# Will this change to a Trainium2 kernel pass its check?

The kernel runs 3 model parts in a row (pe, gru, lumina) on the 8 cores of one Trainium2 chip. It is written with Tile and Bass and kept as a source tree under src/, which a build step joins into one file. The check builds it, runs it in the instruction-level simulator with the race detector on, and compares the outputs with a reference. The source before the change passes.

## The change

~~~diff
--- a/src/common/norm.py
+++ b/src/common/norm.py
@@ -43,10 +43,10 @@
     k.act.after(k.dve, m)
     marks = [(line, affine(k, line, out[:, i], c[:, i], gain(i), bias(i))) for i, line in ((i, (k.dve, k.act)[i % 2]) for i in range(chunks))]
     return marks[-2:]
-def short_norm(k, x_mark, x, xb, c, sq, ln, rstd, chunks, n, width, eps, banks, out, gain, bias, idle):
-    nc, sb = k.nc, k.sb
-    wide = lambda column: column.unsqueeze(2).broadcast_to([P, chunks, n])
-    row = lambda ap: ap.unsqueeze(1).broadcast_to([P, chunks, n])
+def short_norm(k, x_mark, x, xb, c, sq, ln, rstd, chunks, n, width, eps, banks, out, gain, bias, idle, follow):
+    nc, sb, half = k.nc, k.sb, chunks // 2
+    wide = lambda column: column.unsqueeze(2).broadcast_to([P, column.shape[1], n])
+    row = lambda ap, count=chunks: ap.unsqueeze(1).broadcast_to([P, count, n])
     total = sums(k, [(xb[:, i], k.dve, x_mark - 1) for i in range(chunks)], banks[0], n)
     idle(0)
     k.dve.after(k.pe, total)
@@ -60,6 +60,7 @@
     k.dve.after(k.act, squared)
     k.dve.chain(nc.vector.tensor_mul(c, c, wide(gain)))
     k.dve.after(k.act, m)
-    k.dve.chain(nc.vector.tensor_mul(c, c, row(rstd)))
-    return k.dve.mark(nc.vector.tensor_add(out, c, wide(bias)))
+    for i, part in enumerate((slice(0, half), slice(half, chunks))):
+        k.dve.chain(nc.vector.tensor_mul(c[:, part], c[:, part], row(rstd, half)))
+        follow(i, k.dve.mark(nc.vector.tensor_add(out[:, part], c[:, part], wide(bias[:, part]))))
 
--- a/src/lumina/mlp.py
+++ b/src/lumina/mlp.py
@@ -6,13 +6,13 @@
 def hidden(k):
     nc, sb = k.nc, k.sb
     silu, hid = {}, {}
-    k.x.arrived(k.pe, "h2")
     for key in ("l_gate", "l_up"):
         k.stream.wait(k.pe, key)
     for j in range(HC):
         gate, up = sb.bank(BANKS_GATE[j % 2])[:, 0:TOKENS], sb.bank(BANKS_UP[j % 2])[:, 0:TOKENS]
         k.pe.after(k.act, silu.get(j - 2))
         for c in range(KC):
+            k.x.arrived(k.pe, ("h2a", "h2b")[c // 6])
             inst = nc.tensor.matmul(gate, lhsT=sb.l_w_gate[:, c, j * P : (j + 1) * P], rhs=sb.l_h2all[:, :, c], start=(c == 0), stop=(c == KC - 1))
         k.act.after(k.pe, k.pe.mark(inst))
         k.act.after(k.dve, hid.get(j - 2))
@@ -39,7 +39,7 @@
             inst = nc.tensor.matmul(ps, lhsT=sb.l_w_down[:, j, m * P : (m + 1) * P], rhs=sb.l_hid[:, j], start=(j == 0), stop=(j == HC - 1))
         spreads.append(reduce.spread(k, m, ps, k.pe.mark(inst)))
         if m % reduce.HALF == reduce.HALF - 1:
-            reduce.send(k, "ff", spreads, "h2")
+            reduce.send(k, "ff", spreads, "h2b")
     ff, mark = reduce.total(k, "ff", BANK_SUM)
     gate = mod.vector(k, GATE_M, 0, KC).unsqueeze(2).broadcast_to([P, KC, OWN])
     k.dve.after(k.pe, mark)
--- a/src/lumina/output.py
+++ b/src/lumina/output.py
@@ -33,13 +33,15 @@
     k.dve.after(k.act, x_mark)
     k.dve.mark(nc.vector.tensor_tensor(out=sb.l_x2b[:, :, :].rearrange("p (two c) t -> p two (c t)", two=2), in0=x2, in1=twice, op=ALU.add))
     x2_mark = k.dve.mark(nc.vector.tensor_tensor(out=x2, in0=x2, in1=twice, op=ALU.add))
-    h2 = norm.short_norm(
+    def gather(half, mark):
+        chunks = slice(6 * half, 6 * half + 6)
+        k.pool.after(k.dve, mark)
+        k.x.gather(f"h2{'ab'[half]}", sb.l_h2all[:, :, chunks].rearrange("p r c t -> p r (c t)"), sb.l_h2[:, chunks].rearrange("p c t -> p (c t)"), (k.pool, "att1"))
+    norm.short_norm(
         k, x2_mark, sb.l_x2[:, :, :], sb.l_x2b[:, :, :], sb.l_c[:, :, :], sb.l_sq2[:, :, :], sb.l_rstd[:, 1], sb.l_rstd[:, 0], KC, OWN, WIDTH,
-        sb.k_eps[:, 1:2], BANKS_NORM, sb.l_h2[:, :, :], sb.l_g2[:, :], mod.vector(k, SHIFT_M, 0, KC), lambda i: warm(k, BANK_SPARE, (4, 8)[i]),
+        sb.k_eps[:, 1:2], BANKS_NORM, sb.l_h2[:, :, :], sb.l_g2[:, :], mod.vector(k, SHIFT_M, 0, KC), lambda i: warm(k, BANK_SPARE, (4, 8)[i]), gather,
     )
-    k.pool.after(k.dve, h2)
-    k.x.gather("h2", sb.l_h2all[:, :, :, :].rearrange("p r c t -> p r (c t)"), sb.l_h2[:, :, :].rearrange("p c t -> p (c t)"), (k.pool, "att1"))
-    k.pe.after(k.dve, h2)
-    warm(k, BANK_SPARE, 15)
+    k.pe.after(k.dve, k.dve.n)
+    warm(k, BANK_SPARE, 12)
     return x2_mark
 
--- a/src/schedule.py
+++ b/src/schedule.py
@@ -34,7 +34,7 @@
         k.pe.after(k.act, first)
         x2 = lumina.middle(k, x)
         y1.arrived(k, k.sp)
-        k.x.arrived(k.sp, "h2")
+        k.x.arrived(k.sp, "h2b")
     y0.store(k, k.outs[0], 10, 0)
     y1.store(k, k.outs[1], 6, 0)
     with passage(k, "tail", plan.TAIL_USE, (y2,)):
~~~

## Review

The change splits the h2 gather into h2a and h2b, and the waits and the ff sends name the new keys. The first question is where the names h2, gather, arrived and short_norm occur across src/, so that each setter and each waiter of the old key is known.

~~~text
$ grep -rnE 'h2|gather\(|arrived\(|short_norm' src
src/pe/output.py:27:        k.x.arrived(k.pe, f"mix{j}")
src/pe/output.py:47:        sb.k_eps[:, 0:1], BANKS_NORM, sb.pe_h2[:, :, :], lambda i: vectors.col(k, "pe_g_m", i), lambda i: vectors.col(k, "pe_b_m", i), idle,
src/pe/layer.py:42:    k.x.arrived(k.sp, "mix2")
src/pe/layer.py:55:    h2 = output.run(k, x_mark, s, idle)
src/pe/layer.py:57:    act, x2_mark = mlp.up(k, h2, (mod.BANK, mod.send(k, k.mod, h2)))
src/pe/mlp.py:19:            inst = nc.tensor.matmul(ps, lhsT=sb.w_up[:, j // 4, c, (j % 4) * P : (j % 4 + 1) * P], rhs=sb.pe_h2[:, c], start=(c == 0), stop=(c == KC - 1))
src/pe/plan.py:40:    ("pe_h2", A0 + 15360, (P, 8, 160), BF, "wo", "up"),
src/schedule.py:25:        k.x.arrived(k.pool, "nall")
src/schedule.py:29:        y0.arrived(k, k.sp)
src/schedule.py:36:        y1.arrived(k, k.sp)
src/schedule.py:37:        k.x.arrived(k.sp, "h2")
src/schedule.py:44:        y2.arrived(k, k.sp)
src/common/norm.py:46:def short_norm(k, x_mark, x, xb, c, sq, ln, rstd, chunks, n, width, eps, banks, out, gain, bias, idle):
src/common/results.py:14:    def arrived(self, k, line):
src/common/results.py:16:            k.x.arrived(line, key)
src/common/exchange.py:8:            self.arrived(*behind)
src/common/exchange.py:14:    def gather(self, key, dst, src, behind=None):
src/common/exchange.py:18:    def arrived(self, line, key):
src/lumina/reduce.py:20:        k.x.arrived(k.pe, f"{key}{half}")
src/lumina/output.py:36:    h2 = norm.short_norm(
src/lumina/output.py:38:        sb.k_eps[:, 1:2], BANKS_NORM, sb.l_h2[:, :, :], sb.l_g2[:, :], mod.vector(k, SHIFT_M, 0, KC), lambda i: warm(k, BANK_SPARE, (4, 8)[i]),
src/lumina/output.py:40:    k.pool.after(k.dve, h2)
src/lumina/output.py:41:    k.x.gather("h2", sb.l_h2all[:, :, :, :].rearrange("p r c t -> p r (c t)"), sb.l_h2[:, :, :].rearrange("p c t -> p (c t)"), (k.pool, "att1"))
src/lumina/output.py:42:    k.pe.after(k.dve, h2)
src/lumina/mlp.py:9:    k.x.arrived(k.pe, "h2")
src/lumina/mlp.py:16:            inst = nc.tensor.matmul(gate, lhsT=sb.l_w_gate[:, c, j * P : (j + 1) * P], rhs=sb.l_h2all[:, :, c], start=(c == 0), stop=(c == KC - 1))
src/lumina/mlp.py:22:            inst = nc.tensor.matmul(up, lhsT=sb.l_w_up[:, c, j * P : (j + 1) * P], rhs=sb.l_h2all[:, :, c], start=(c == 0), stop=(c == KC - 1))
src/lumina/mlp.py:42:            reduce.send(k, "ff", spreads, "h2")
src/lumina/plan.py:32:    ("l_h2all", V0 + 6144, (P, 8, 12, 32), BF, "l_in", "l_ff"),
src/lumina/plan.py:54:    ("l_h2", V0 + 23296, (P, 12, 32), BF, "l_wo", "l_wo"),
src/lumina/plan.py:63:    "l_h2", "l_h2all",
src/lumina/plan.py:66:    "k_mats", "l_mod", "l_recv", "l_x2", "l_h2all", "l_w_gate", "l_w_up", "l_w_down", "l_sg", "l_hid", "l_send", "l_c2", "l_y", "l_yn",
src/lumina/mod.py:37:    k.x.gather("mod", sb.l_mod[:, :, :], sb.l_modown[:, :])
src/lumina/mod.py:41:    k.x.arrived(k.dve, "mod")
src/lumina/enter.py:35:    k.x.gather("nall", sb.l_nall[:, :, :, :].rearrange("p r c t -> p r (c t)"), sb.l_nT[:, :, :].rearrange("p c t -> p (c t)"), (k.pool, "mod"))
src/lumina/enter.py:58:        k.x.arrived(line, "nall")
~~~

The grep listed one gather of h2 at lumina/output.py 41, waits at mlp.py 9 and schedule.py 37, and a key in the send at mlp.py 42. What do gather, arrived and behind do in common/exchange.py, and which semaphores and counts do they use?

~~~text
$ cat -n src/common/exchange.py | sed -n '1,60p'
1	class Exchange:
2	    def __init__(self, tc, nc):
3	        self.tc, self.nc = tc, nc
4	        self.left, self.sent = tc.alloc_semaphore("exchange_left"), 0
5	        self.came = {}
6	    def send(self, key, dst, src, behind=None, **pattern):
7	        if behind:
8	            self.arrived(*behind)
9	        sem = self.tc.alloc_semaphore(f"came_{key}")
10	        self.nc.gpsimd.remote_dma_broadcast_einops(dst, src, sem, self.left, **pattern)
11	        self.sent += self.nc.gpsimd.remote_dma_broadcast_local_sem_inc
12	        self.came[key] = (sem, 16)
13	        return self.sent
14	    def gather(self, key, dst, src, behind=None):
15	        return self.send(key, dst, src, behind, repeat="R p f -> S p R f")
16	    def scatter(self, key, dst, src, behind=None):
17	        return self.send(key, dst, src, behind, rearrange="R p S f -> S p R f")
18	    def arrived(self, line, key):
19	        sem, value = self.came[key]
20	        if line.seen.get(key, 0) < value:
21	            line.e.wait_ge(sem, value)
22	            line.seen[key] = value
23	    def departed(self, line, sent):
24	        if line.seen.get("left", 0) < sent:
25	            line.e.wait_ge(self.left, sent)
26	            line.seen["left"] = sent
~~~

The grep showed h2 as a variable at lumina/output.py 36, 40 and 42 and as a key at 41. What does the rest of lumina/output.py order before and after the norm?

~~~text
$ cat -n src/lumina/output.py | sed -n '1,50p'
1	from src.common import banks, norm
2	from src.common.names import ALU, P
3	from src.common.warm import warm
4	from src.lumina import mod, reduce
5	from src.lumina.config import GATE_A, KC, OWN, SHIFT_M, TOKENS, WIDTH, XC
6	BANKS, BANK_SUM, BANKS_NORM, BANK_SPARE = (banks.of(n) for n in ("part", "sum", "l_norm", "warm_wo2"))
7	def partials(k, mixed):
8	    nc, sb = k.nc, k.sb
9	    spreads = []
10	    for h in range(3):
11	        k.pe.after(k.dve, mixed[h])
12	    for i in range(2):
13	        k.stream.wait(k.pe, f"l_w_o{i}")
14	    for m in range(KC):
15	        ps = sb.bank(BANKS[m % 4])[:, 0:TOKENS]
16	        cols = slice(m * P, (m + 1) * P)
17	        if m >= 4:
18	            k.pe.after(*spreads[m - 4])
19	        nc.tensor.matmul(ps, lhsT=sb.l_w_o[:, 0, cols], rhs=sb.l_mix[:, 0], start=True, stop=False)
20	        mark = k.pe.mark(nc.tensor.matmul(ps, lhsT=sb.l_w_o[0:64, 1, cols], rhs=sb.l_mix[0:64, 1], start=False, stop=True))
21	        spreads.append(reduce.spread(k, m, ps, mark))
22	        if m % reduce.HALF == reduce.HALF - 1:
23	            reduce.send(k, "att", spreads, "nall")
24	def finish(k, x_mark):
25	    nc, sb = k.nc, k.sb
26	    warm(k, BANK_SPARE, 10)
27	    att, mark = reduce.total(k, "att", BANK_SUM)
28	    gate = mod.vector(k, GATE_A, 0, KC).unsqueeze(2).broadcast_to([P, KC, OWN])
29	    k.dve.after(k.pe, mark)
30	    k.dve.chain(nc.vector.tensor_mul(sb.l_x2[:, :, :], att, gate))
31	    twice = sb.l_xT[:, :, :].rearrange("p c t -> p (c t)").unsqueeze(1).broadcast_to([P, 2, XC * OWN])
32	    x2 = sb.l_x2[:, :, :].rearrange("p (two c) t -> p two (c t)", two=2)
33	    k.dve.after(k.act, x_mark)
34	    k.dve.mark(nc.vector.tensor_tensor(out=sb.l_x2b[:, :, :].rearrange("p (two c) t -> p two (c t)", two=2), in0=x2, in1=twice, op=ALU.add))
35	    x2_mark = k.dve.mark(nc.vector.tensor_tensor(out=x2, in0=x2, in1=twice, op=ALU.add))
36	    h2 = norm.short_norm(
37	        k, x2_mark, sb.l_x2[:, :, :], sb.l_x2b[:, :, :], sb.l_c[:, :, :], sb.l_sq2[:, :, :], sb.l_rstd[:, 1], sb.l_rstd[:, 0], KC, OWN, WIDTH,
38	        sb.k_eps[:, 1:2], BANKS_NORM, sb.l_h2[:, :, :], sb.l_g2[:, :], mod.vector(k, SHIFT_M, 0, KC), lambda i: warm(k, BANK_SPARE, (4, 8)[i]),
39	    )
40	    k.pool.after(k.dve, h2)
41	    k.x.gather("h2", sb.l_h2all[:, :, :, :].rearrange("p r c t -> p r (c t)"), sb.l_h2[:, :, :].rearrange("p c t -> p (c t)"), (k.pool, "att1"))
42	    k.pe.after(k.dve, h2)
43	    warm(k, BANK_SPARE, 15)
44	    return x2_mark
~~~

exchange.py 4 allocates a shared left semaphore, line 9 one semaphore per key, and line 12 records the value 16; output.py 41 held the gather behind att1, output.py 42 held PE on the norm's mark. What orders short_norm's DVE writes?

~~~text
$ cat -n src/common/norm.py | sed -n '1,70p'
1	from src.common.names import ACT, ALU, P
2	def affine(k, line, out, x, scale, shift):
3	    if line is k.act:
4	        return line.mark(k.nc.scalar.activation(out=out, in_=x, func=ACT.Identity, scale=scale, bias=shift))
5	    return line.mark(k.nc.vector.tensor_scalar(out=out, in0=x, scalar1=scale, scalar2=shift, op0=ALU.mult, op1=ALU.add))
6	def sums(k, parts, bank, n):
7	    ps = k.sb.bank(bank)[:, 0:n]
8	    for i, (part, line, mark) in enumerate(parts):
9	        k.pe.after(line, mark)
10	        inst = k.nc.tensor.matmul(ps, lhsT=k.sb.k_ones[:, :], rhs=part, start=(i == 0), stop=(i == len(parts) - 1))
11	    return k.pe.mark(inst)
12	def root(k, bank, n, mark, width, eps, ln, rstd):
13	    nc = k.nc
14	    k.act.after(k.pe, mark)
15	    m = k.act.mark(nc.scalar.activation(out=ln, in_=k.sb.bank(bank)[:, 0:n], func=ACT.Ln, scale=1.0 / width, bias=eps))
16	    k.act.after(k.act, m)
17	    m = k.act.mark(nc.scalar.activation(out=rstd, in_=ln, func=ACT.Exp, scale=-0.5))
18	    return m
19	def feature_norm(k, x, x_mark, parts, c, sq, ln, rstd, chunks, n, width, eps, banks, out, gain, bias, idle=None):
20	    nc, sb = k.nc, k.sb
21	    total = sums(k, parts, banks[0], n)
22	    mean = sb.bank(banks[0])[:, 0:n].unsqueeze(1).broadcast_to([P, chunks, n])
23	    k.dve.after(k.pe, total)
24	    k.dve.after(k.dve, x_mark)
25	    half, squares, centred = chunks // 2, [], {}
26	    for a, b in ((0, half), (half, chunks)):
27	        centred[a] = k.dve.mark(
28	            nc.vector.scalar_tensor_tensor(out=c[:, a:b], in0=mean[:, a:b], scalar=-1.0 / width, in1=x[:, a:b], op0=ALU.mult, op1=ALU.add)
29	        )
30	    if idle:
31	        idle(0)
32	    for a, b in ((0, half), (half, chunks)):
33	        k.act.after(k.dve, centred[a])
34	        m = k.act.mark(nc.scalar.activation(out=sq[:, a:b], in_=c[:, a:b], func=ACT.Square))
35	        squares += [(sq[:, i], k.act, m) for i in range(a, b)]
36	    total = sums(k, squares, banks[1], n)
37	    if idle:
38	        idle(1)
39	    m = root(k, banks[1], n, total, width, eps, ln, rstd)
40	    k.dve.after(k.act, m)
41	    k.dve.after(k.dve, centred[half])
42	    m = k.dve.chain(nc.vector.tensor_mul(c, c, rstd.unsqueeze(1).broadcast_to([P, chunks, n])))
43	    k.act.after(k.dve, m)
44	    marks = [(line, affine(k, line, out[:, i], c[:, i], gain(i), bias(i))) for i, line in ((i, (k.dve, k.act)[i % 2]) for i in range(chunks))]
45	    return marks[-2:]
46	def short_norm(k, x_mark, x, xb, c, sq, ln, rstd, chunks, n, width, eps, banks, out, gain, bias, idle):
47	    nc, sb = k.nc, k.sb
48	    wide = lambda column: column.unsqueeze(2).broadcast_to([P, chunks, n])
49	    row = lambda ap: ap.unsqueeze(1).broadcast_to([P, chunks, n])
50	    total = sums(k, [(xb[:, i], k.dve, x_mark - 1) for i in range(chunks)], banks[0], n)
51	    idle(0)
52	    k.dve.after(k.pe, total)
53	    k.dve.after(k.dve, x_mark)
54	    centred = k.dve.chain(nc.vector.scalar_tensor_tensor(out=c, in0=row(sb.bank(banks[0])[:, 0:n]), scalar=-1.0 / width, in1=x, op0=ALU.mult, op1=ALU.add))
55	    k.act.after(k.dve, centred)
56	    squared = k.act.mark(nc.scalar.activation(out=sq, in_=c, func=ACT.Square))
57	    total = sums(k, [(sq[:, i], k.act, squared) for i in range(chunks)], banks[1], n)
58	    idle(1)
59	    m = root(k, banks[1], n, total, width, eps, ln, rstd)
60	    k.dve.after(k.act, squared)
61	    k.dve.chain(nc.vector.tensor_mul(c, c, wide(gain)))
62	    k.dve.after(k.act, m)
63	    k.dve.chain(nc.vector.tensor_mul(c, c, row(rstd)))
64	    return k.dve.mark(nc.vector.tensor_add(out, c, wide(bias)))
~~~

norm.py 60 to 64 put a chained multiply by gain behind squared and a chained multiply by rstd behind the Exp mark; a marked add follows. The change adds DVE marks and a k.dve.n reference. Where are after, mark, chain and n defined in src/, and which lines read n of a line?

~~~text
$ grep -rnE 'def (after|mark|chain|vector|bank|warm|departed|stream|wait)\b|\.n\b|class ' src
src/main.py:11:class Kern:
src/pe/first.py:51:        k.pe.after(k.act, k.act.n)
src/pe/norm.py:5:class Norm:
src/pe/output.py:44:    k.wo_done = k.pe.n
src/pe/layer.py:10:class Loads:
src/pe/mlp.py:23:            k.up_done[j // 4] = k.pe.n
src/pe/mlp.py:47:    k.down_done = k.pe.n
src/pe/project.py:29:class Chunks:
src/pe/attention.py:9:class State:
src/gru/layer.py:16:class Entry:
src/gru/steps.py:8:class Steps:
src/common/warm.py:1:def warm(k, bank, count):
src/common/arena.py:16:class Arena:
src/common/arena.py:31:    def bank(self, first, count=1):
src/common/sections.py:13:            line.after(line, line.n)
src/common/lines.py:1:class Line:
src/common/lines.py:5:        self.n = 0
src/common/lines.py:7:    def mark(self, inst):
src/common/lines.py:9:        self.n += 1
src/common/lines.py:10:        return self.n
src/common/lines.py:11:    def chain(self, inst):
src/common/lines.py:15:    def after(self, line, value):
src/common/lines.py:19:class Batch:
src/common/lines.py:21:        self.name, self.sem, self.n = name, tc.alloc_semaphore(f"batch_{name}"), 0
src/common/lines.py:24:        self.n += 16
src/common/lines.py:27:        if line.seen.get(self.name, 0) < self.n:
src/common/lines.py:28:            line.e.wait_ge(self.sem, self.n)
src/common/lines.py:29:            line.seen[self.name] = self.n
src/common/stream.py:2:class Stream:
src/common/stream.py:17:    def wait(self, line, key):
src/common/results.py:3:class Rows:
src/common/rope.py:2:class Tables:
src/common/rope.py:25:class Turn:
src/common/exchange.py:1:class Exchange:
src/common/exchange.py:23:    def departed(self, line, sent):
src/common/softmax.py:2:class Pass:
src/build.py:43:class Module:
src/build.py:112:            self.edit(n.lineno, line.index(n.name.encode(), line.index(b"class " if isinstance(n, ast.ClassDef) else b"def ", n.col_offset) + 4), n.name, self.prefix + n.name)
src/lumina/layer.py:9:    k.sp.after(k.pe, k.pe.n)
src/lumina/layer.py:12:class Angles:
(41 lines in all)
~~~

The grep showed Line with mark, chain, after and n in common/lines.py and k.act.n and k.pe.n used elsewhere. What exactly do mark, chain, after and the seen cache do?

~~~text
$ cat -n src/common/lines.py | sed -n '1,35p'
1	class Line:
2	    def __init__(self, tc, engine, name):
3	        self.e, self.name = engine, name
4	        self.sem = tc.alloc_semaphore(f"line_{name}")
5	        self.n = 0
6	        self.seen = {}
7	    def mark(self, inst):
8	        inst.then_inc(self.sem, 1)
9	        self.n += 1
10	        return self.n
11	    def chain(self, inst):
12	        value = self.mark(inst)
13	        self.after(self, value)
14	        return value
15	    def after(self, line, value):
16	        if value and self.seen.get(line.name, 0) < value:
17	            self.e.wait_ge(line.sem, value)
18	            self.seen[line.name] = value
19	class Batch:
20	    def __init__(self, tc, name):
21	        self.name, self.sem, self.n = name, tc.alloc_semaphore(f"batch_{name}"), 0
22	    def load(self, engine, out, in_):
23	        engine.dma_start(out=out, in_=in_).then_inc(self.sem, 16)
24	        self.n += 16
25	        return self
26	    def done(self, line):
27	        if line.seen.get(self.name, 0) < self.n:
28	            line.e.wait_ge(self.sem, self.n)
29	            line.seen[self.name] = self.n
~~~

lines.py 7 to 18 make a mark one increment and chain a mark with a self wait, so the two halves' multiplies and adds are ordered on DVE. schedule.py 37 now has SP wait for h2b only. What follows that wait on SP?

~~~text
$ cat -n src/schedule.py | sed -n '1,60p'
1	from concourse import mybir
2	from src.common.results import Rows
3	from src.common.sections import passage, trunk
4	from src.gru import layer as gru
5	from src.lumina import enter, plan
6	from src.lumina import layer as lumina
7	from src.lumina import mlp as mlp_of_lumina
8	from src.pe import layer as pe
9	from src.pe import mlp
10	def run(k):
11	    with k.tc.manual_schedule(engines={mybir.EngineType.SP}):
12	        stages(k)
13	def stages(k):
14	    sb = k.sb
15	    y0, y1, y2 = Rows(k, "y0", 160, 1024), Rows(k, "y1", 96, 768), Rows(k, "y2", 32, 1536)
16	    with trunk(k, "trunk"):
17	        y, entry = pe.run(k)
18	        angles = lumina.Angles(k)
19	        g, late, early = gru.run(k, entry, [lambda: None, lambda: lumina.prefetch_late(k)])
20	        x = enter.norm_and_send(k, g, late)
21	        ones = enter.blank(k)
22	        wide, narrow = mlp.rows(k, y)
23	        k.pe.after(k.dve, narrow)
24	        angles.make(k)
25	        k.x.arrived(k.pool, "nall")
26	        y0.send(k, 0, 128, sb.pe_y0n[:, 0], (k.act, wide))
27	        y0.send(k, 128, 32, sb.pe_y0n[0:32, 1], (k.dve, narrow))
28	        lumina.heads(k, angles.mark, ones)
29	        y0.arrived(k, k.sp)
30	    with passage(k, "middle", plan.MIDDLE_USE, (y1,)):
31	        y1.send(k, 64, 32, sb.g_y1[0:32, 1], (k.act, late[1]))
32	        first = early()[1]
33	        y1.send(k, 0, 64, sb.g_y1[0:64, 0], (k.act, first))
34	        k.pe.after(k.act, first)
35	        x2 = lumina.middle(k, x)
36	        y1.arrived(k, k.sp)
37	        k.x.arrived(k.sp, "h2")
38	    y0.store(k, k.outs[0], 10, 0)
39	    y1.store(k, k.outs[1], 6, 0)
40	    with passage(k, "tail", plan.TAIL_USE, (y2,)):
41	        rows = mlp_of_lumina.run(k, x2)
42	        y2.send(k, 0, 32, sb.l_yn[:, :], *rows)
43	        k.x.departed(k.pool, k.x.sent)
44	        y2.arrived(k, k.sp)
45	    y2.store(k, k.outs[2], 2, 0)
~~~

schedule.py 37 closes the middle passage with an SP wait and line 40 opens the tail; line 43 waits for departures at the end. What do passage and trunk do at a boundary, and which lines order the release of a passage's tiles?

~~~text
$ cat -n src/common/sections.py | sed -n '1,50p'
1	from contextlib import contextmanager
2	def trunk(k, name):
3	    return k.tc.tile_critical(name=name)
4	@contextmanager
5	def passage(k, name, uses, rows=()):
6	    fin = k.tc.alloc_semaphore(f"fin_{name}")
7	    lines = (k.pe, k.act, k.dve, k.pool, k.sp)
8	    done = {(fin, len(lines)): k.sb.whole(uses)}
9	    done |= {(r.got, 1): [r.buf[:, :, :]] for r in rows}
10	    with k.tc.tile_critical(name=name, done=done):
11	        yield
12	        for line in lines:
13	            line.after(line, line.n)
14	            line.e.nop().then_inc(fin, 1)
~~~

Lines 30 and 40 of schedule.py open the two passages with plan.MIDDLE_USE and plan.TAIL_USE. Where do l_h2all and l_h2 lie in lumina/plan.py, who shares those bytes, and from which stage to which?

~~~text
$ cat -n src/lumina/plan.py | sed -n '1,75p'
1	from src.common.names import BF, F32, P
2	from src.pe.plan import A0
3	W0 = 68608
4	V0 = 4096
5	L0, L1 = A0, A0 + 29184 + 18048
6	ROWS = (
7	    ("l_w_qkv", W0, (P, 12, 576), BF, "down", "l_qkv"),
8	    ("l_w_o", W0 + 13824, (P, 2, 1536), BF, "down", "l_wo"),
9	    ("l_w_mod0", A0 + 29184, (P, 12, 640), BF, "wo", "wo"),
10	    ("l_w_mod3", A0 + 44544, (P, 12, 128), BF, "wo", "wo"),
11	    ("l_w_mod1", 4096, (P, 12, 256), BF, "att", "wo"),
12	    ("l_w_mod2", A0 + 20736, (P, 12, 128), BF, "wo", "wo"),
13	    ("l_w_gate", W0 + 47616, (P, 12, 512), BF, "gru", "l_ff"),
14	    ("l_w_up", W0 + 59904, (P, 12, 512), BF, "gru", "l_ff"),
15	    ("l_w_down", W0 + 72192, (P, 4, 1536), BF, "gru", "l_down"),
16	    ("l_silu", 3264, (P, 12), BF, "start", "wo"),
17	    ("l_modown", 3296, (P, 9), F32, "start", "gru"),
18	    ("l_mod", 3360, (P, 8, 9), F32, "start", "end"),
19	    ("l_g1", 3648, (P, 12), F32, "start", "end"),
20	    ("l_g2", 3712, (P, 12), F32, "start", "end"),
21	    ("l_th", 3776, (P, 12), F32, "start", "gru"),
22	    ("l_c0", 3872, (P, 12), F32, "start", "gru"),
23	    ("l_n", L0, (P, 768), BF, "l_in", "l_in"),
24	    ("l_nT", L0 + 1536, (P, 6, 32), BF, "l_in", "l_in"),
25	    ("l_nall", L0 + 7680, (P, 8, 6, 32), BF, "up", "l_in"),
26	    ("l_xT", L1, (P, 6, 32), BF, "l_in", "l_wo"),
27	    ("l_angx", W0 + 84480, (P, 8, 2, 32, 2), BF, "gru", "l_in"),
28	    ("l_angn", W0 + 86528, (P, 2, 2, 32), BF, "gru", "l_in"),
29	    ("l_cosT", W0 + 86784, (P, 256), BF, "gru", "l_qkv"),
30	    ("l_sinT", W0 + 87296, (P, 256), BF, "gru", "l_qkv"),
31	    ("l_recv", V0, (P, 8, 384), BF, "l_in", "l_down"),
32	    ("l_h2all", V0 + 6144, (P, 8, 12, 32), BF, "l_in", "l_ff"),
33	    ("l_hT", V0 + 12288, (P, 12, 256), BF, "l_in", "l_qkv"),
34	    ("l_sq", V0 + 18432, (P, 3, 256), BF, "l_qkv", "l_qkv"),
35	    ("l_rs", V0 + 19968, (P, 3, 256), F32, "l_qkv", "l_qkv"),
36	    ("l_ln", V0 + 23040, (P, 3, 256), F32, "l_qkv", "l_qkv"),
37	    ("l_qg", V0 + 26112, (P, 3, 256), BF, "l_qkv", "l_qkv"),
38	    ("l_t1", V0 + 27648, (P, 3, 256), BF, "l_qkv", "l_qkv"),
39	    ("l_t2", V0 + 29184, (P, 3, 256), BF, "l_qkv", "l_qkv"),
40	    ("l_qa", V0 + 30720, (P, 3, 256), BF, "l_in", "l_att"),
41	    ("l_ka", V0 + 32256, (P, 3, 256), BF, "l_in", "l_att"),
42	    ("l_va", V0 + 33792, (P, 2, 3, 128), BF, "l_in", "l_att"),
43	    ("l_PT", V0 + 35328, (P, 3, 2, 256), BF, "l_att", "l_att"),
44	    ("l_lnr", V0 + 38400, (P, 2, 256), F32, "l_att", "l_att"),
45	    ("l_rl", V0 + 40448, (P, 2, 256), F32, "l_att", "l_att"),
46	    ("l_m2", V0 + 42496, (P, 6), BF, "l_att", "l_att"),
47	    ("l_mix", V0 + 42528, (P, 2, 256), BF, "l_att", "l_wo"),
48	    ("l_send", V0 + 43552, (P, 8, 12, 32), BF, "l_wo", "l_down"),
49	    ("l_x2", V0 + 18432, (P, 12, 32), F32, "l_wo", "l_down"),
50	    ("l_x2b", V0 + 19968, (P, 12, 32), BF, "l_wo", "l_wo"),
51	    ("l_c", V0 + 20736, (P, 12, 32), F32, "l_wo", "l_wo"),
52	    ("l_sq2", V0 + 22272, (P, 12, 32), BF, "l_wo", "l_wo"),
53	    ("l_rstd", V0 + 23040, (P, 2, 32), F32, "l_wo", "l_wo"),
54	    ("l_h2", V0 + 23296, (P, 12, 32), BF, "l_wo", "l_wo"),
55	    ("l_hid", V0 + 24064, (P, 4, 256), BF, "l_ff", "l_down"),
56	    ("l_sg", V0 + 26112, (P, 2, 256), F32, "l_ff", "l_ff"),
57	    ("l_c2", V0 + 28160, (P, 12, 32), F32, "l_down", "l_down"),
58	    ("l_y", V0 + 29696, (P, 12, 32), BF, "l_down", "end"),
59	    ("l_yn", V0 + 30464, (32, 1536), BF, "l_down", "end"),
60	)
61	MIDDLE_USE = (
62	    "k_mats", "k_eps", "pe_y0", "g_w_o", "g_hC", "g_b_o", "g_y1", "l_mod", "l_g2", "l_recv", "l_x2", "l_xT", "l_x2b", "l_c", "l_sq2", "l_rstd",
63	    "l_h2", "l_h2all",
64	)
65	TAIL_USE = (
66	    "k_mats", "l_mod", "l_recv", "l_x2", "l_h2all", "l_w_gate", "l_w_up", "l_w_down", "l_sg", "l_hid", "l_send", "l_c2", "l_y", "l_yn",
67	)
~~~

plan.py 32 and 54 put l_h2all at V0 + 6144 and l_h2 at V0 + 23296; sections.py 12 to 14 end a passage with one increment per line. Open hazards are h2a bytes only covered by h2b on SP, the shared left count, the l_recv reuse, and the key rename. The send at lumina/mlp.py 42 takes the key as its fourth argument and lumina/output.py 23 passes nall there. In lumina/reduce.py, which line waits for that key, and how are the halves of l_recv written and read?

~~~text
$ cat -n src/lumina/reduce.py | sed -n '1,40p'
1	from src.lumina.config import KC, OWN
2	HALF = KC // 2
3	def spread(k, m, ps, mark):
4	    dst, src = k.sb.l_send[:, :, m], ps.rearrange("p (s t) -> p s t", t=OWN)
5	    line, copy = ((k.act, k.nc.scalar.copy), (k.dve, k.nc.vector.tensor_copy))[m % 2]
6	    line.after(k.pe, mark)
7	    k.x.departed(line, k.send_free)
8	    return line, line.mark(copy(dst, src))
9	def send(k, key, spreads, behind):
10	    half = len(spreads) // HALF - 1
11	    chunks = slice(HALF * half, HALF * (half + 1))
12	    for line, mark in spreads[-2:]:
13	        k.pool.after(line, mark)
14	    dst = k.sb.l_recv[:, :, :].rearrange("p r (m t) -> p r m t", t=OWN)[:, :, chunks].rearrange("p r m t -> p r (m t)")
15	    k.x.scatter(f"{key}{half}", dst, k.sb.l_send[:, :, chunks].rearrange("p s m t -> p s (m t)"), (k.pool, behind))
16	def total(k, key, bank):
17	    ps = k.sb.bank(bank)[:, 0 : KC * OWN]
18	    for half in range(2):
19	        cols = slice(HALF * OWN * half, HALF * OWN * (half + 1))
20	        k.x.arrived(k.pe, f"{key}{half}")
21	        for r in range(8):
22	            inst = k.nc.tensor.matmul(ps[:, cols], lhsT=k.sb.k_ident[:, :], rhs=k.sb.l_recv[:, r, cols], start=(r == 0), stop=(r == 7))
23	    return ps.rearrange("p (m t) -> p m t", t=OWN), k.pe.mark(inst)
~~~

reduce.py 7 and 15 show that ACT and DVE wait on the left count send_free, and that POOL waits for behind before each scatter into l_recv. exchange.py 11 raises sent per send. What does lumina/mlp.py do around line 29, and what stands ahead of h2a's wait on PE?

~~~text
$ cat -n src/lumina/mlp.py | sed -n '1,75p'
1	from src.common import banks
2	from src.common.names import ACT, P
3	from src.lumina import mod, reduce
4	from src.lumina.config import GATE_M, HC, KC, OWN, TOKENS
5	BANKS_GATE, BANKS_UP, BANKS_DOWN, BANK_SUM, BANKS_ROWS = (banks.of(n) for n in ("gate", "gated", "part2", "sum2", "rows2"))
6	def hidden(k):
7	    nc, sb = k.nc, k.sb
8	    silu, hid = {}, {}
9	    k.x.arrived(k.pe, "h2")
10	    for key in ("l_gate", "l_up"):
11	        k.stream.wait(k.pe, key)
12	    for j in range(HC):
13	        gate, up = sb.bank(BANKS_GATE[j % 2])[:, 0:TOKENS], sb.bank(BANKS_UP[j % 2])[:, 0:TOKENS]
14	        k.pe.after(k.act, silu.get(j - 2))
15	        for c in range(KC):
16	            inst = nc.tensor.matmul(gate, lhsT=sb.l_w_gate[:, c, j * P : (j + 1) * P], rhs=sb.l_h2all[:, :, c], start=(c == 0), stop=(c == KC - 1))
17	        k.act.after(k.pe, k.pe.mark(inst))
18	        k.act.after(k.dve, hid.get(j - 2))
19	        silu[j] = k.act.mark(nc.scalar.activation(out=sb.l_sg[:, j % 2], in_=gate, func=ACT.Silu))
20	        k.pe.after(k.dve, hid.get(j - 2))
21	        for c in range(KC):
22	            inst = nc.tensor.matmul(up, lhsT=sb.l_w_up[:, c, j * P : (j + 1) * P], rhs=sb.l_h2all[:, :, c], start=(c == 0), stop=(c == KC - 1))
23	        k.dve.after(k.pe, k.pe.mark(inst))
24	        k.dve.after(k.act, silu[j])
25	        hid[j] = k.dve.mark(nc.vector.tensor_mul(sb.l_hid[:, j], sb.l_sg[:, j % 2], up))
26	    return hid
27	def run(k, x2_mark):
28	    nc, sb = k.nc, k.sb
29	    k.send_free = k.x.sent
30	    hid = hidden(k)
31	    k.stream.wait(k.pe, "l_down")
32	    spreads = []
33	    for m in range(KC):
34	        ps = sb.bank(BANKS_DOWN[m % 4])[:, 0:TOKENS]
35	        if m >= 4:
36	            k.pe.after(*spreads[m - 4])
37	        for j in range(HC):
38	            k.pe.after(k.dve, hid[j])
39	            inst = nc.tensor.matmul(ps, lhsT=sb.l_w_down[:, j, m * P : (m + 1) * P], rhs=sb.l_hid[:, j], start=(j == 0), stop=(j == HC - 1))
40	        spreads.append(reduce.spread(k, m, ps, k.pe.mark(inst)))
41	        if m % reduce.HALF == reduce.HALF - 1:
42	            reduce.send(k, "ff", spreads, "h2")
43	    ff, mark = reduce.total(k, "ff", BANK_SUM)
44	    gate = mod.vector(k, GATE_M, 0, KC).unsqueeze(2).broadcast_to([P, KC, OWN])
45	    k.dve.after(k.pe, mark)
46	    k.dve.chain(nc.vector.tensor_mul(sb.l_c2[:, :, :], ff, gate))
47	    k.dve.after(k.dve, x2_mark)
48	    y = k.dve.mark(nc.vector.tensor_add(sb.l_y[:, :, :], sb.l_c2[:, :, :], sb.l_x2[:, :, :]))
49	    low, high = (sb.bank_bf(b)[0:32] for b in BANKS_ROWS)
50	    k.pe.after(k.dve, y)
51	    for c in range(KC):
52	        inst = nc.tensor.transpose((low, high)[c // 6][:, (c % 6) * P : (c % 6 + 1) * P], sb.l_y[:, c], sb.k_ident[:, :])
53	    turned, half = k.pe.mark(inst), KC * P // 2
54	    k.act.after(k.pe, turned)
55	    k.dve.after(k.pe, turned)
56	    return (
57	        (k.act, k.act.mark(nc.scalar.copy(sb.l_yn[:, 0:half], low[:, 0:half]))),
58	        (k.dve, k.dve.mark(nc.vector.tensor_copy(sb.l_yn[:, half : 2 * half], high[:, 0:half]))),
59	    )
~~~

mlp.py 29 takes all sends so far as send_free, with PE waiting for h2 at line 9 before stream waits. plan.py gives tile offsets and stage spans, while sections.py 8 calls sb.whole. How does common/arena.py place the tiles and the banks, and what does it hand to the done map at line 8 of sections.py?

~~~text
$ cat -n src/common/arena.py | sed -n '1,60p'
1	from src.common.names import BF, F32, P
2	from src.common.stages import STAGES
3	FIRST, END = 16512, 229344
4	BANK = 512
5	WIDTH = {BF: 2, F32: 4}
6	def row_bytes(shape, dtype):
7	    n = WIDTH[dtype]
8	    for d in shape[1:]:
9	        n *= d
10	    return n
11	def clash(a, b):
12	    (_, at_a, shape_a, type_a, from_a, to_a), (_, at_b, shape_b, type_b, from_b, to_b) = a, b
13	    bytes_meet = at_a < at_b + row_bytes(shape_b, type_b) and at_b < at_a + row_bytes(shape_a, type_a)
14	    stage = STAGES.index
15	    return bytes_meet and stage(from_a) <= stage(to_b) and stage(from_b) <= stage(to_a)
16	class Arena:
17	    def __init__(self, nc, rows):
18	        self.rows = list(rows)
19	        for i, a in enumerate(self.rows):
20	            assert a[1] % 32 == 0 and FIRST + a[1] + row_bytes(a[2], a[3]) <= END, a
21	            for b in self.rows[:i]:
22	                assert not clash(a, b), (a, b)
23	        self._whole = {}
24	        for name, at, shape, dtype, _, _ in self.rows:
25	            self._whole[name] = nc.alloc_sbuf_tensor_at(name, list(shape), dtype, offset=FIRST + at)
26	            setattr(self, name, self._whole[name])
27	        self._psum = nc.alloc_psum_tensor("psum_banks", [P, 8 * BANK], F32)
28	    def whole(self, names):
29	        shapes = {name: shape for name, _, shape, _, _, _ in self.rows}
30	        return [*(self._whole[n][tuple(slice(None) for _ in shapes[n])] for n in names), self._psum[:, :]]
31	    def bank(self, first, count=1):
32	        return self._psum[:, first * BANK : (first + count) * BANK]
33	    def bank_bf(self, first, count=1):
34	        return self.bank(first, count).bitcast(BF)
~~~

The lines close the read, reuse, count and name hazards; the semaphore pool and the effect of a remote write outlasting fin stay open. Does the changed kernel pass?

## Verdict

1. One h2 gather becomes h2a (chunks 0 to 5) and h2b (chunks 6 to 11), each with its own semaphore at 16 (exchange.py 9 to 12).
2. Reads of l_h2all: mlp.py 9 waited for h2. Now PE waits for h2a before chunk 0 and h2b before chunk 6. Both waits precede the up reads at line 22.
3. Norm: lines.py 11 to 14 make each half's multiply finish before its add. POOL waits for that add's mark before the gather; the halves are disjoint, so the second half writes nothing that the first send reads.
4. l_recv reuse: the ff scatter waits on POOL for h2b (reduce.py 15). Its sender issues h2b behind the DVE mark, which follows output.py 29, the wait for PE's att sums.
5. l_send reuse: send_free is the total at mlp.py 29, and exchange.py 11 adds the extra send. Its waiters precede the next ff send, so no later increment can meet that count.
6. SP waits for h2b and not for h2a, so no wait before fin names h2a, although l_h2all is listed. PE's own tail wait orders its reads, and arena.py 22 refuses clashing spans. This weighs most and likely holds.
7. No cycle appears: h2a needs att1 and the norm.
8. Open: the semaphore pool was not shown; one extra send likely fits.

Forecast: passes.

## The check

~~~text
tile_stack_pe_gru_lumina.py: 46 modules, 1833 lines
Relative error of output 0 in the simulator: 2.944e-03
Relative error of output 1 in the simulator: 3.911e-03
Relative error of output 2 in the simulator: 4.374e-03
1 passed
~~~

## What the pass rests on

The run answered that the changed kernel passes. SP's wait at schedule.py 37 names h2b, so the PE wait for h2a in mlp.py likely carries most. Does lib/concourse/race_detector.pyi let a later send's arrival prove an earlier one's?

~~~text
$ cat -n lib/concourse/race_detector.pyi | sed -n '100,165p'
(library or docs, not printed)
~~~

Those lines of the stub did not show whether h2b's arrival covers h2a's. The wait on POOL in gather of lumina/output.py is the sharper choice, since norm.py gives each half its own mark. Does h2b's send fail when it keeps only the first half's mark?

In lumina/output.py, gather makes POOL wait for the DVE mark of each half's add before it sends that half of l_h2. With the wait kept for h2a and dropped for h2b, POOL holds the first mark, while the second multiply and add follow on DVE. The read of chunks 6 to 11 by the send of h2b is then not ordered behind the add that writes them. The race detector should report a RaceCondition on l_h2, unless the read comes so early that the check on unwritten or foreign bytes stops it first.

~~~diff
--- a/src/lumina/output.py
+++ b/src/lumina/output.py
@@ -35,7 +35,7 @@
     x2_mark = k.dve.mark(nc.vector.tensor_tensor(out=x2, in0=x2, in1=twice, op=ALU.add))
     def gather(half, mark):
         chunks = slice(6 * half, 6 * half + 6)
-        k.pool.after(k.dve, mark)
+        k.pool.after(k.dve, None if half else mark)
         k.x.gather(f"h2{'ab'[half]}", sb.l_h2all[:, :, chunks].rearrange("p r c t -> p r (c t)"), sb.l_h2[:, chunks].rearrange("p c t -> p (c t)"), (k.pool, "att1"))
     norm.short_norm(
         k, x2_mark, sb.l_x2[:, :, :], sb.l_x2b[:, :, :], sb.l_c[:, :, :], sb.l_sq2[:, :, :], sb.l_rstd[:, 1], sb.l_rstd[:, 0], KC, OWN, WIDTH,
~~~

The check should fail with a data race: likely a RaceCondition between the DVE add into chunks 6 to 11 of l_h2 and the read of those bytes by the h2b send on POOL.

~~~text
tile_stack_pe_gru_lumina.py: 46 modules, 1833 lines
E   concourse.bass_interp.WorkerFailure: Worker process crashed during simulation: 1 (exit code 1), 2 (exit code 1), 3 (exit code 1), 4 (exit code 1), 5 (exit code 1), 6 (exit code 1), 7 (exit code 1), 8 (exit code 1)
E   Worker 1 raised RuntimeError: Attempt to read data for sbuf tensor timed_kernel/l_h2_219 (id: 124) accessed memory that's potentially conflicting with
E     - timed_kernel/l_ln_201 (debug: Some(OpDebugInfo(OpDebugInfoData { op_name: None, tensorizer_id: None, filename: Some("tile_stack_pe_gru_lumina.py"), lineno: Some(38), bass_funcname: Some("common_arena__Arena.__init__"), kernel_name: Some("test_tile_stack_pe_gru_lumina:timed_kernel"), 
E    [len(self.mem_ids) = 129]
E   caused by RuntimeError: in instruction I-3919: OpDebugInfo(OpDebugInfoData { op_name: None, tensorizer_id: None, filename: Some("tile_stack_pe_gru_lumina.py"), lineno: Some(58), bass_funcname: Some("common_exchange__Exchange.send"), kernel_name: Some("test_tile_stack_pe_gru_lumina:timed_kernel"), 
E   (The other workers' errors are in this exception's `raised`, and on stderr.)
1 failed
~~~

## Why

In src/lumina/output.py, gather makes POOL wait for a DVE mark before each send of l_h2; in src/common/norm.py each half's add supplies that mark. The changed kernel passed; with the wait dropped for h2b alone, worker 1 failed on a read of l_h2 in Exchange.send. That run bears out this wait alone: PE's waits for h2a and h2b, SP's wait for h2b, POOL's wait before the ff sends and the send_free count were not isolated.

The verdict was right; the try's closing forecast named a data race, but the message is a potential conflict with l_ln, whose bytes in src/lumina/plan.py include those of l_h2.

In these runs, the kernels that passed sent l_h2 behind the mark of the add that wrote the bytes sent, and the one that dropped this wait for h2b failed.

Read before the verdict: src/common/exchange.py:1-60, src/lumina/output.py:1-50, src/common/norm.py:1-70, src/common/lines.py:1-35, src/schedule.py:1-60, src/common/sections.py:1-50, src/lumina/plan.py:1-75, src/lumina/reduce.py:1-40, src/lumina/mlp.py:1-75, src/common/arena.py:1-60.
